# Will this change to a Trainium2 kernel pass its check?

The kernel runs 3 model parts in a row (ditl, santa, persimmon) on the 8 cores of one Trainium2 chip. It is written with Tile and Bass and kept as a source tree under src/, which a build step joins into one file. The check builds it, runs it in the instruction-level simulator with the race detector on, and compares the outputs with a reference. The source before the change passes.

## The change

~~~diff
--- a/src/ditl/layer.py
+++ b/src/ditl/layer.py
@@ -33,7 +33,6 @@
         ln.first(env, m)
         exchange.gather(cc, 0, m.z0[:], m.part0[:], "R i f -> S R (i f)")
         exchange.gather(cc, 1, m.xs0[:], m.xt0[:], "R p k i -> S p R k i")
-        exchange.settle(env, m.xt0)
         exchange.gather(cc, 2, m.xs1[:], m.xt1[:], "R p k i -> S p R k i")
         consts.build_rest(env)
         qkv.prepare(env, m)
--- a/src/persimmon/layer.py
+++ b/src/persimmon/layer.py
@@ -26,7 +26,7 @@
     weights.out(env)
 def norm(env):
     m, c = env.santa, env.persimmon
-    steps = {1: lambda s: ln.level(env, c, s, m.y12, m.pairs32), 3: lambda s: ln.run(env, c, s)}
+    steps = {0: lambda s: ln.level(env, c, s, m.y12, m.pairs32), 2: lambda s: ln.run(env, c, s)}
     return lambda s, n: steps[n](s) if n in steps else None
 def share(env, cc, slot):
     exchange.gather(cc, slot, env.persimmon.hs[:], env.persimmon.h[:], "R p k i -> S p R k i")
@@ -36,7 +36,7 @@
     return exchange.from_cores(cc, slot, (5, 6, 7), [xr[16 * i : 16 * i + 16, :] for i in range(3)], src, [xr[:]])
 def project(env):
     proj.collect(env, env.persimmon)
-    return lambda s: proj.run(env, env.persimmon, s)
+    return lambda s, n: proj.run(env, env.persimmon, s) if n == 1 else None
 def rotate(env):
     turns.run(env, env.persimmon)
 def base(env):
@@ -44,22 +44,24 @@
 def score(env):
     m, placed = env.persimmon, []
     steps = {
-        1: lambda s: placed.append(turns.place(env, m, s)),
-        2: lambda s: (placed.pop()(), scores.part(env, m, s, 0)),
-        3: lambda s: (scores.part(env, m, s, 1), scores.part(env, m, s, 2)),
+        0: lambda s: placed.append(turns.place(env, m, s)),
+        1: lambda s: (placed.pop()(), scores.part(env, m, s, 0)),
+        2: lambda s: (scores.part(env, m, s, 1), scores.part(env, m, s, 2)),
     }
     return lambda s, n: steps[n](s) if n in steps else None
 def maxima(env):
     softmax.maxima(env, env.persimmon)
-def exponents(env):
-    return lambda s, n: softmax.exponents(env, env.persimmon, s) if n == 2 else None
 def weigh(env):
-    softmax.spread(env, env.persimmon)
-    steps = {0: (values.sums, values.first), 1: (values.rest,), 2: (values.mixes,)}
+    m = env.persimmon
     def step(s, n):
-        for f in steps.get(n, ()):
-            f(env, env.persimmon, s)
+        if n == 1:
+            softmax.exponents(env, m, s)
+            softmax.spread(env, m, s)
+        if n == 3:
+            values.sums(env, m, s)
     return step
+def weigh_rest(env):
+    values.run(env, env.persimmon)
 def mix(env, cc, slot):
     exchange.gather(cc, slot, env.persimmon.mixes[:], env.persimmon.mix[:], "R p k t -> S p R k t")
 def output(env, cc, slot):
--- a/src/persimmon/softmax.py
+++ b/src/persimmon/softmax.py
@@ -17,13 +17,13 @@
 def exponents(env, m, s):
     s.act.up(env.nc.scalar.activation(m.p9[:], m.e9[:], ACT.Exp, scale=cfg.SCALE))
     s.free(s.act, m.p9, m.e9)
-def spread(env, m):
+def spread(env, m, s):
     nc, c = env.nc, env.consts
-    with section(env, "c_spread") as s:
-        wide = m.p9[:, :, 0:8].unsqueeze(3).broadcast_to([128, 24, 8, 8])
-        for half in range(2):
-            g = slice(12 * half, 12 * half + 12)
-            s.dve.up(nc.vector.tensor_tensor(out=m.px[:, g, 0:8, :], in0=wide[:, g], in1=c.eight[:].unsqueeze(1).unsqueeze(1).broadcast_to([128, 12, 8, 8]), op=MUL))
-        s.dve.up(nc.vector.tensor_tensor(out=m.px[:, :, 8, :], in0=m.p9[:, :, 8:9].broadcast_to([128, 24, 8]), in1=c.first8[:].unsqueeze(1).broadcast_to([128, 24, 8]), op=MUL))
-        s.free(s.dve, m.p9, m.px, c.eight, c.first8)
+    nc.vector.wait_ge(s.act.sem, s.act.n)
+    wide = m.p9[:, :, 0:8].unsqueeze(3).broadcast_to([128, 24, 8, 8])
+    for half in range(2):
+        g = slice(12 * half, 12 * half + 12)
+        s.dve.up(nc.vector.tensor_tensor(out=m.px[:, g, 0:8, :], in0=wide[:, g], in1=c.eight[:].unsqueeze(1).unsqueeze(1).broadcast_to([128, 12, 8, 8]), op=MUL))
+    s.dve.up(nc.vector.tensor_tensor(out=m.px[:, :, 8, :], in0=m.p9[:, :, 8:9].broadcast_to([128, 24, 8]), in1=c.first8[:].unsqueeze(1).broadcast_to([128, 24, 8]), op=MUL))
+    s.free(s.dve, m.p9, m.px, c.eight, c.first8)
 
--- a/src/persimmon/values.py
+++ b/src/persimmon/values.py
@@ -1,6 +1,9 @@
+from src.common import warm
+from src.common.section import section
 from src.common.types import ADD, BF16, MUL
 def sums(env, m, s):
     nc, c, a = env.nc, env.consts, env.arena
+    nc.tensor.wait_ge(s.dve.sem, s.dve.n)
     ps, turned = a.bank(0), a.bank(2).bitcast(BF16)[0:64, 0:192]
     for h in range(4):
         nc.tensor.transpose(turned[:, 48 * h : 48 * h + 48], m.v[:, h, :], c.ident[0:48, 0:48])
@@ -15,7 +18,8 @@
     by_head = lambda ap: ap.rearrange("p (h b) -> p b h", h=4)
     by_pair = lambda ap: ap.rearrange("p (b h) -> p b h", h=4)
     s.dve.up(nc.vector.tensor_tensor(out=by_pair(m.vp[:]), in0=by_head(turned), in1=by_pair(m.vp[:]), op=MUL))
-    s.free(s.pe, m.v, c.ident, c.ones)
+    s.free(s.pe, m.v, m.px, c.ident, c.ones)
+    s.free(s.dve, m.rec, m.vp, *a.banks(0, 2))
 def part(env, m, s, j):
     nc, o, v = env.nc, env.arena.bank(1), env.stream.get(f"c_v{j}")
     for g in range(8 * j, 8 * j + 8):
@@ -24,19 +28,22 @@
             last = nc.tensor.matmul(o[:, 16 * g : 16 * g + 16], v[:, g % 8, i * 128 : (i + 1) * 128], rhs, start=i == 0, stop=i == 3)
     s.pe.up(last)
     s.free(s.pe, v, m.px, env.arena.psum[1])
-def first(env, m, s):
-    part(env, m, s, 0)
-def rest(env, m, s):
-    nc, o = env.nc, env.arena.bank(1)
-    for j in (1, 2):
-        part(env, m, s, j)
-    nc.vector.wait_ge(s.pe.sem, s.pe.n)
-    for rows in (slice(0, 64), slice(64, 128)):
-        src = o[rows, 0:384].rearrange("p (g k n) -> p g k n", k=2, n=8)[:, :, rows.start // 64, :]
-        s.dve.up(nc.vector.tensor_tensor(out=m.u[rows].rearrange("p (g n) -> p g n", n=8), in0=src, in1=m.rec[rows].rearrange("p (g n) -> p g n", n=8), op=MUL))
-    nc.vector.wait_ge(s.dve.sem, s.dve.n)
-    s.dve.up(nc.vector.tensor_tensor(out=m.u[0:64], in0=m.u[0:64], in1=m.vp[:], op=ADD))
-    s.free(s.dve, m.rec, m.vp, *env.arena.banks(0))
+def run(env, m):
+    nc, c, o = env.nc, env.consts, env.arena.bank(1)
+    with section(env, "c_values", 0) as s:
+        for j in range(3):
+            part(env, m, s, j)
+        nc.vector.wait_ge(s.pe.sem, s.pe.n)
+        for rows in (slice(0, 64), slice(64, 128)):
+            src = o[rows, 0:384].rearrange("p (g k n) -> p g k n", k=2, n=8)[:, :, rows.start // 64, :]
+            s.dve.up(nc.vector.tensor_tensor(out=m.u[rows].rearrange("p (g n) -> p g n", n=8), in0=src, in1=m.rec[rows].rearrange("p (g n) -> p g n", n=8), op=MUL))
+        nc.vector.wait_ge(s.dve.sem, s.dve.n)
+        s.dve.up(nc.vector.tensor_tensor(out=m.u[0:64], in0=m.u[0:64], in1=m.vp[:], op=ADD))
+        for _ in range(4):
+            warm.one(env, 2)
+        mixes(env, m, s)
+        s.free(s.pe, c.ones, c.blocks)
+        s.free(s.dve, m.rec, m.vp, *env.arena.banks(0))
 def mixes(env, m, s):
     nc, c, out = env.nc, env.consts, env.arena.bank(3)[:, 0:96]
     nc.tensor.wait_ge(s.dve.sem, s.dve.n)
--- a/src/santa/attention.py
+++ b/src/santa/attention.py
@@ -1,3 +1,4 @@
+from src.common import warm
 from src.common.section import section
 from src.common.types import ACT, AX, BF16, MAX
 from src.santa import qkv
@@ -70,16 +71,6 @@
         self.last[i] = s.dve.up(nc.vector.tensor_copy(mix[:, h, 128 * (t % 3) : 128 * (t % 3) + 128], bank))
         if i == self.n - 1:
             s.free(s.dve, mix)
-    def gather_values(self):
-        self.values = qkv.values(self.env, self.m, self.s, 7)
-        self.busy[7] = (self.s.dve, self.values)
-    def later_queries(self, h, b):
-        env, m, s = self.env, self.m, self.s
-        self.claim(b)
-        self.busy[b] = (s.act, qkv.queries(env, m, s, 1, h, b))
-        if h:
-            s.free(s.pe, m.xs1, m.wf)
-            s.free(s.act, m.bias)
     def project(self, *banks):
         for b in banks:
             self.nc.tensor.wait_ge(self.s.dve.sem, self.last[2 * (self.products.at // 4) + 1 - self.first])
@@ -100,10 +91,25 @@
         s.free(s.act, *banks(0, 2), at=a.weighed[n - 1])
         s.free(s.act, m.q, m.p, m.nm, m.sums, m.rec, m.mixq)
 def early(env, m, products):
+    def values(a):
+        a.values = qkv.values(env, m, a.s, 7)
+        a.busy[7] = (a.s.dve, a.values)
+    def keep_warm(a):
+        for _ in range(2):
+            warm.one(env, 6)
+        a.s.free(a.s.pe, env.consts.ones, env.consts.blocks)
     part(env, m, "b_attention0", 0, 0, 6, products, {
-        1: lambda a: a.gather_values(), 3: lambda a: a.later_queries(0, 1), 4: lambda a: a.later_queries(1, 3),
+        1: values, 2: keep_warm, 3: keep_warm, 4: keep_warm,
         5: lambda a: a.project(6, 7), 6: lambda a: a.project(1, 3), 7: lambda a: a.project(6, 7), 8: lambda a: a.project(1, 3), 9: lambda a: a.project(6, 7, 1, 3),
     })
-def late(env, m, products):
-    part(env, m, "b_attention1", 1, 6, 6, products, {i: lambda a: a.project(6, 7) for i in (5, 6, 7, 8)})
+def late(env, m, products, second):
+    def level(a):
+        second.spread(a.s)
+        second.level(a.s, bank=6)
+    def turn(a):
+        a.nc.tensor.wait_ge(a.s.dve.sem, a.s.dve.n)
+        second.turn(a.s, (6, 7))
+        a.busy.update({6: (a.s.dve, a.s.dve.n), 7: (a.s.act, a.s.act.n)})
+    part(env, m, "b_attention1", 1, 6, 6, products, {
+        0: level, 3: turn, **{i: lambda a: a.project(6, 7) for i in (5, 6, 7, 8)}, 9: lambda a: a.project(6, 7, 1, 3)})
 
--- a/src/santa/ffn.py
+++ b/src/santa/ffn.py
@@ -10,15 +10,13 @@
     return ((m.h2s0a, m.h2s0b), (m.h2s1a, m.h2s1b))[g]
 def weights(env, n, k):
     return env.stream.get(f"b_up{n // 2}")[:, k, n % 2 * 128 : n % 2 * 128 + 128]
-def up_first(env, m, bias, between):
+def up_first(env, m, bias):
     nc, a = env.nc, env.arena
     with section(env, "b_up0", 0) as s:
         for ks in (FIRST, SECOND):
             for n in range(4):
                 for k in ks:
                     last = nc.tensor.matmul(a.bank(4 + n)[:, 0:384], weights(env, n, k), moving(m, 0, k), start=k == FIRST[0], stop=k == SECOND[-1])
-                if ks is FIRST and n == 1:
-                    between(s)
                 if ks is SECOND:
                     nc.scalar.wait_ge(s.pe.sem, s.pe.up(last))
                     s.act.up(gelu(env, m, s, 0, n, a.bank(4 + n), bias))
@@ -69,23 +67,24 @@
         s.free(s.pe, *hids, *ws)
         s.free(s.act, part, at=out)
     return part
-def add_up(env, m, g, t, which, b, stats=None, go=False):
+def add_up(env, m, s, g, t, b, stats=None, go=False):
     nc, a, z, y, x1 = env.nc, env.arena, getattr(m, f"z{t}"), getattr(m, f"y{g}{t}"), (m.x10, m.x11)[g]
+    for pair in range(2):
+        ps, cols = a.bank(b + pair), slice(512 * pair, 512 * pair + 512)
+        for h in range(2):
+            at = 512 * (pair + 2 * h)
+            last = nc.tensor.matmul(ps[64 * h : 64 * h + 64], env.consts.fold[:, 48 * t : 48 * t + 64], z[:, at : at + 512], start=True, stop=True)
+        if go and pair:
+            env.stream.go(nc.tensor)
+        nc.vector.wait_ge(s.pe.sem, s.pe.up(last))
+        n = s.dve.up(nc.vector.tensor_tensor(out=y[:, cols], in0=ps, in1=x1[:, cols], op=ADD))
+        if stats is not None:
+            nc.vector.wait_ge(s.dve.sem, n)
+            s.dve.up(nc.vector.bn_stats(out=stats[:, 6 * pair : 6 * pair + 6], in_=y[:, cols]))
+            s.free(s.dve, stats)
+    s.free(s.dve, *a.banks(b, b + 1), y, x1)
+    s.free(s.pe, z, env.consts.fold)
+def sums(env, m, g, t, which, b, go=False):
     with section(env, f"b_sum{g}{t}", which) as s:
-        for pair in range(2):
-            ps, cols = a.bank(b + pair), slice(512 * pair, 512 * pair + 512)
-            for h in range(2):
-                at = 512 * (pair + 2 * h)
-                last = nc.tensor.matmul(ps[64 * h : 64 * h + 64], env.consts.fold[:, 48 * t : 48 * t + 64], z[:, at : at + 512], start=True, stop=True)
-            if go and pair:
-                env.stream.go(nc.tensor)
-            nc.vector.wait_ge(s.pe.sem, s.pe.up(last))
-            n = s.dve.up(nc.vector.tensor_tensor(out=y[:, cols], in0=ps, in1=x1[:, cols], op=ADD))
-            if stats is not None:
-                nc.vector.wait_ge(s.dve.sem, n)
-                s.dve.up(nc.vector.bn_stats(out=stats[:, 6 * pair : 6 * pair + 6], in_=y[:, cols]))
-                s.free(s.dve, stats)
-        s.free(s.dve, *a.banks(b, b + 1), y, x1)
-        s.free(s.pe, z, env.consts.fold)
-    return y
+        add_up(env, m, s, g, t, b, go=go)
 
--- a/src/santa/layer.py
+++ b/src/santa/layer.py
@@ -41,29 +41,21 @@
         attention.early(env, m, products)
         for t in range(3):
             give(cc, 3 + t, m, 0, t)
-        attention.late(env, m, products)
-        for t in range(2):
+        qkv.later(env, m)
+        sums(env, 0, 0, (6, 7))
+        attention.late(env, m, products, second(env, 0))
+        share(env, cc, 9, 0)
+        for t in range(3):
             give(cc, 6 + t, m, 1, t)
-        banks = iter((1, 3, 1, 3))
-        norm(env, 0, lambda s, busy: products.one(s, next(banks), busy))
-        give(cc, 8, m, 1, 2)
-        share(env, cc, 9, 0)
-        env.second = norm(env, 1, lambda s, busy: [warm.one(env, 3) for _ in range(2)])
-def norm(env, g, idle):
-    m, c, x = env.santa, env.consts, env.ditl.y
-    second, busy = ln.Second(env, m, g, (c.power3, c.power4)[g], [env.pack_b.at[n][0] for n in ("g_m", "b_m")]), {}
-    with section(env, f"b_x1{g}", 0) as s:
-        out.add(env, m, s, g, 0, x)
-    with section(env, f"b_ln2{g}", 1) as s:
-        out.add(env, m, s, g, 1, x)
-        second.spread(s)
-        second.level(s, lambda: idle(s, busy))
-        if g == 0:
-            env.nc.tensor.wait_ge(s.dve.sem, s.dve.n)
-            second.turn(s)
-        else:
-            s.free(s.pe, c.ones, c.blocks, *env.arena.banks(2))
-    return second
+        env.stream.sent(m.po10, m.po11, m.po12)
+        weights.down(env, range(4))
+def sums(env, g, which, banks):
+    with section(env, f"b_x1{g}", which) as s:
+        for pair in range(2):
+            out.add(env, env.santa, s, g, pair, env.ditl.y, banks[pair])
+def second(env, g):
+    c, at = env.consts, env.pack_b.at
+    return ln.Second(env, env.santa, g, (c.power3, c.power4)[g], [at[n][0] for n in ("g_m", "b_m")])
 def share(env, cc, slot, g):
     m = env.santa
     for i, part in enumerate("ab"):
@@ -72,40 +64,44 @@
         if i == 0:
             exchange.settle(env, src)
 def up_half(env):
-    tc, m, stream, per = env.tc, env.santa, env.stream, env.persimmon
-    b_up = env.pack_b.at["b_up"][0]
+    tc, m, c, stream, per = env.tc, env.santa, env.consts, env.stream, env.persimmon
+    b_up, one = env.pack_b.at["b_up"][0], second(env, 1)
+    ffn.up_first(env, m, b_up)
+    sums(env, 1, 2, (1, 3))
     landing = [t[:] for t in ffn.tokens(m, 1)] + [env.y0_all[:, :, :], m.z0[:], m.z1[:], m.z2[:], per.hs[:]]
+    def level(s):
+        one.spread(s)
+        one.level(s)
+    ffn.up(env, m, 0, 2, b_up, level)
     with tc.collective(replica_groups=ALL, shared_outs=landing, sems=7) as cc:
-        ffn.up_first(env, m, b_up, env.second.turn)
+        with section(env, "b_ln2", 1) as s:
+            one.turn(s)
         share(env, cc, 0, 1)
+        stream.sent(m.h21a, m.h21b)
         persimmon.coefficients(env)
-        stream.sent(m.h21a, m.h21b)
-        weights.down(env, range(4))
+        persimmon_weights.keys(env, (0,))
+        ffn.up(env, m, 0, 3, b_up)
+        stream.pause()
         ditl.finish(env, cc, 2)
         for part in range(4):
             ffn.up(env, m, 1, part, b_up)
             stream.pause()
-            if part == 0:
-                persimmon_weights.keys(env, (0,))
+            if part < 3:
+                persimmon.load_projection(env, part)
             else:
-                persimmon.load_projection(env, part - 1)
+                persimmon.load_values(env, (0,))
             if part in (1, 2):
                 out.add_bias(env, m, part - 1, 6, 2)
         down(env, cc, 3, 1, 2, 0, persimmon.turn_first_keys(env))
         ditl.store(env, 0, 1)
-        persimmon.load_values(env, (0,))
-        down(env, cc, 4, 1, 0, 1)
+        persimmon.load_values(env, (1,))
+        down(env, cc, 4, 1, 0, 1, lambda s, n: ffn.add_up(env, m, s, 1, 2, 4, per.work) if n == 2 else None)
         ditl.store(env, 2, 3)
-        persimmon.load_values(env, (1,))
-        ffn.add_up(env, m, 1, 2, 2, 4, per.work)
+        persimmon.load_values(env, (2,))
         down(env, cc, 5, 1, 1, 0, persimmon.norm(env), [lambda: persimmon.share(env, cc, 6)])
-        ditl.store(env, 4, 5)
-        persimmon.load_values(env, (2,))
-        ffn.add_up(env, m, 1, 0, 2, 6)
-        ffn.up(env, m, 0, 2, b_up)
-        stream.pause()
-        ditl.store(env, 6, 7)
-        ffn.add_up(env, m, 1, 1, 2, 6)
+        ditl.store(env, 4, 5, 6, 7)
+        ffn.sums(env, m, 1, 0, 2, 4)
+        ffn.sums(env, m, 1, 1, 2, 2)
 def down(env, cc, slot, g, t, which, between=None, ahead=()):
     m = env.santa
     part = ffn.down(env, m, g, t, which, between)
@@ -127,23 +123,22 @@
     tc, m, c, stream = env.tc, env.santa, env.persimmon, env.stream
     landing = [c.xr[:], c.mixes[:], c.ys[:], m.z0[:], m.z1[:], m.z2[:]] + [y[:, :, :, :] for y in env.y1]
     with tc.collective(replica_groups=ALL, shared_outs=landing, sems=12) as cc:
-        ffn.up(env, m, 0, 3, env.pack_b.at["b_up"][0], persimmon.project(env))
-        stream.pause()
+        down(env, cc, 4, 0, 0, 1, persimmon.project(env))
         persimmon.rotate(env)
         exchange.switch(env, persimmon.share_rows(env, cc, 0), *(to_core_0(env, cc, 1 + t, 1, t) for t in (2, 0, 1)))
         store(env, 5, 3, 4)
         persimmon.load_output(env)
-        down(env, cc, 4, 0, 0, 0, persimmon.score(env))
+        down(env, cc, 5, 0, 1, 0, persimmon.score(env))
         persimmon.base(env)
         persimmon.maxima(env)
-        down(env, cc, 5, 0, 1, 1, persimmon.exponents(env))
-        ffn.add_up(env, m, 0, 0, 2, 4)
+        ffn.sums(env, m, 0, 0, 2, 4)
         exchange.switch(env, to_core_0(env, cc, 6, 0, 0))
-        down(env, cc, 7, 0, 2, 0, persimmon.weigh(env), [lambda: persimmon.mix(env, cc, 8)])
+        down(env, cc, 7, 0, 2, 1, persimmon.weigh(env))
+        persimmon.weigh_rest(env)
+        persimmon.mix(env, cc, 8)
         store(env, 0)
-        ffn.add_up(env, m, 0, 1, 2, 4)
-        warm.up(env, 10, 2, 1)
-        ffn.add_up(env, m, 0, 2, 0, 4, go=True)
+        ffn.sums(env, m, 0, 1, 2, 4)
+        ffn.sums(env, m, 0, 2, 1, 4, go=True)
         last = persimmon.output(env, cc, 11)
         exchange.switch(env, to_core_0(env, cc, 9, 0, 1), to_core_0(env, cc, 10, 0, 2), last)
         stream.pause()
--- a/src/santa/ln.py
+++ b/src/santa/ln.py
@@ -28,22 +28,22 @@
     def spread(self, s):
         norm.aggregate(self.nc, s, self.w, 2)
         s.free(s.dve, self.m.work)
-    def level(self, s, idle=lambda: None):
+    def level(self, s, idle=lambda: None, bank=0):
         m, c, g = self.m, self.env.consts, self.g
         x1, xn = ((m.x10, m.xn20), (m.x11, m.xn21))[g]
-        norm.level(self.nc, s, xn[:], norm.chunks(x1), self.w, 2, cfg.EPS, c.minus_half, self.power, m.pairs32, self.env.arena.bank(0), idle)
+        norm.level(self.nc, s, xn[:], norm.chunks(x1), self.w, 2, cfg.EPS, c.minus_half, self.power, m.pairs32, self.env.arena.bank(bank), idle)
         s.free(s.pe, m.pairs32)
-        s.free(s.dve, x1, xn, m.work, self.power, *self.env.arena.banks(0))
+        s.free(s.dve, x1, xn, m.work, self.power, *self.env.arena.banks(bank))
         s.free(s.pool, self.power, c.minus_half)
-    def turn(self, s):
+    def turn(self, s, banks=(0, 2)):
         nc, m, c, a, g = self.nc, self.m, self.env.consts, self.env.arena, self.g
         xn, first, second = ((m.xn20, m.h20a, m.h20b), (m.xn21, m.h21a, m.h21b))[g]
-        for b, ks in ((0, range(0, 5)), (2, range(5, 8))):
-            tiles = [a.bank(b).bitcast(BF16)[:, 128 * i : 128 * i + 128] for i in range(len(ks))]
+        for b, ks in enumerate((range(0, 5), range(5, 8))):
+            tiles = [a.bank(banks[b]).bitcast(BF16)[:, 128 * i : 128 * i + 128] for i in range(len(ks))]
             for dst, k in zip(tiles, ks):
                 last = nc.tensor.transpose(dst, xn[:, 128 * k : 128 * k + 128], c.ident[:])
             n = s.pe.up(last)
-            (nc.vector, nc.scalar)[b // 2].wait_ge(s.pe.sem, n)
+            (nc.vector, nc.scalar)[b].wait_ge(s.pe.sem, n)
             for src, k in zip(tiles, ks):
                 for h in range(2):
                     tile = k + 8 * h
@@ -54,6 +54,6 @@
                     else:
                         s.act.up(nc.scalar.activation(out, src[:, 64 * h : 64 * h + 48], ACT.Identity, bias=shift, scale=gain))
         s.free(s.pe, xn, c.ident)
-        s.free(s.dve, first, m.cols, *a.banks(0))
-        s.free(s.act, second, m.cols, *a.banks(2))
+        s.free(s.dve, first, m.cols, *a.banks(banks[0]))
+        s.free(s.act, second, m.cols, *a.banks(banks[1]))
 
--- a/src/santa/out.py
+++ b/src/santa/out.py
@@ -31,8 +31,8 @@
             count, n = busy[b]
             self.env.nc.tensor.wait_ge(count.sem, n)
         busy[b] = self.run(s, b, dve=False)
-def add(env, m, s, g, pair, x):
-    nc, c, b = env.nc, env.consts, 4 + 2 * (1 - g) + pair
+def add(env, m, s, g, pair, x, b):
+    nc, c = env.nc, env.consts
     ps, own, cols = env.arena.bank(b), slice(64 * g, 64 * g + 64), slice(512 * pair, 512 * pair + 512)
     nc.tensor.matmul(ps, m.pairs16[own], x[own, cols], start=True, stop=False, skip_group_check=True)
     halves = [(h, slice(64 * h, 64 * h + 48)) for h in range(2)]
--- a/src/santa/plan.py
+++ b/src/santa/plan.py
@@ -41,8 +41,8 @@
     "x11": ([128, 1024], F32, A + 16 * KB),
     "xn20": ([128, 1024], BF16, A + 20 * KB),
     "xn21": ([128, 1024], BF16, A + 22 * KB),
-    **{f"h2{g}a": ([128, 10, 48], BF16, A + 24 * KB + 1536 * g) for g in range(2)},
-    **{f"h2{g}b": ([128, 6, 48], BF16, A + 24 * KB + 1536 * g + 960) for g in range(2)},
+    **{f"h2{g}a": ([128, 10, 48], BF16, A + (6, 24)[g] * KB) for g in range(2)},
+    **{f"h2{g}b": ([128, 6, 48], BF16, A + (6, 24)[g] * KB + 960) for g in range(2)},
     "h2s1a": ([128, 8, 10, 48], BF16, A + 40 * KB),
     "h2s1b": ([128, 8, 6, 48], BF16, A + 47 * KB + 512),
     "h2s0a": ([128, 8, 10, 48], BF16, A + 52 * KB),
--- a/src/santa/qkv.py
+++ b/src/santa/qkv.py
@@ -42,6 +42,13 @@
                 s.dve.up(nc.vector.tensor_copy(by_tiles(dst[:, g * 384 : (g + 1) * 384]), src))
             s.free(s.dve, dst)
         s.free(s.dve, m.kvs)
+def later(env, m):
+    with section(env, "b_q1", 1) as s:
+        for h in range(2):
+            queries(env, m, s, 1, h, 4 + h)
+            s.free(s.act, *env.arena.banks(4 + h))
+        s.free(s.pe, m.xs1, m.wf)
+        s.free(s.act, m.q, m.bias)
 def values(env, m, s, b):
     nc, ps = env.nc, env.arena.bank(b).bitcast(BF16)[:, 0:768]
     for t in range(6):
~~~

## Review

The change moves santa, persimmon and ditl stages between sections and drops one exchange.settle. Which files make up src/, so that the placement code can be located?

~~~text
$ wc -l src/*
     1 src/NAME
   206 src/build.py
    28 src/common/arena.py
     6 src/common/bias.py
    15 src/common/columns.py
    58 src/common/consts.py
    10 src/common/env.py
    50 src/common/exchange.py
    18 src/common/groups.py
    53 src/common/norm.py
    26 src/common/section.py
    40 src/common/stream.py
     5 src/common/tokens.py
    15 src/common/types.py
    17 src/common/warm.py
     5 src/common/weights.py
    85 src/ditl/attention.py
     6 src/ditl/config.py
    54 src/ditl/ffn.py
    82 src/ditl/layer.py
    37 src/ditl/ln.py
    64 src/ditl/mod.py
    35 src/ditl/out.py
    72 src/ditl/pipeline.py
    48 src/ditl/plan.py
    94 src/ditl/qkv.py
    17 src/ditl/weights.py
    24 src/main.py
     5 src/persimmon/config.py
    23 src/persimmon/keys.py
    71 src/persimmon/layer.py
    25 src/persimmon/ln.py
    15 src/persimmon/out.py
    43 src/persimmon/plan.py
    25 src/persimmon/prepare.py
    23 src/persimmon/proj.py
    49 src/persimmon/rotate.py
    18 src/persimmon/scores.py
    28 src/persimmon/softmax.py
    50 src/persimmon/values.py
    13 src/persimmon/weights.py
   108 src/santa/attention.py
     5 src/santa/config.py
    90 src/santa/ffn.py
    39 src/santa/fold.py
   153 src/santa/layer.py
    58 src/santa/ln.py
    67 src/santa/out.py
    56 src/santa/plan.py
    51 src/santa/qkv.py
    13 src/santa/weights.py
     9 src/schedule.py
  2208 total
~~~

The listing showed 2208 lines in all, with a plan.py in each of the three part folders. What does src/santa/plan.py place at A + 6 KB, where the change puts h20a and h20b, and which tiles share those bytes?

~~~text
$ cat -n src/santa/plan.py | sed -n '1,56p'
1	from src.common.types import BF16, F32, KB
2	A = 4 * KB
3	T = A + 196 * KB
4	SLOTS = [A + (100 + 8 * i) * KB for i in range(12)]
5	ROWS = lambda at: ([128, 2048], BF16, at)
6	TABLE = {
7	    "wf": ([128, 8, 512], BF16, A + 44 * KB),
8	    "ga": ([128, 2, 2, 8], BF16, A + 58 * KB + 512),
9	    "ga32": ([128, 2, 2, 8], F32, A + 58 * KB + 576),
10	    "fold": ([128, 2, 256], F32, A + 59 * KB),
11	    "rows": ([44, 128], BF16, A + 43 * KB),
12	    "cols": ([128, 44], F32, T + 6688),
13	    "bias": ([128, 4], F32, T + 6880),
14	    "work": ([128, 64], F32, A + 8 * KB),
15	    "brow": ([128, 1024], BF16, A),
16	    "xn": ([128, 1024], BF16, A + 6 * KB),
17	    **{f"xt{g}": ([128, 8, 48], BF16, A + 40 * KB + 768 * g) for g in range(2)},
18	    "xs0": ([128, 8, 8, 48], BF16, A + 12 * KB),
19	    "xs1": ([128, 8, 8, 48], BF16, A + 18 * KB),
20	    "kv": ([128, 2, 96], BF16, A + 42 * KB),
21	    "kvs": ([128, 8, 2, 96], BF16, A + 64 * KB),
22	    "q": ([128, 2, 768], BF16, A + 28 * KB),
23	    "kt": ([128, 768], BF16, A + 31 * KB),
24	    "vt": ([128, 768], BF16, A + 32 * KB + 512),
25	    "v": ([128, 6, 128], BF16, A + 34 * KB),
26	    "p": ([128, 3, 768], BF16, A + 35 * KB + 512),
27	    "pt": ([128, 2, 768], BF16, A + 24 * KB),
28	    "mixq": ([128, 2, 128], BF16, A + 5 * KB),
29	    "nm": ([128, 12], F32, A + 5 * KB + 512),
30	    "sums": ([128, 12], F32, A + 5 * KB + 576),
31	    "rec": ([128, 12], F32, A + 5 * KB + 640),
32	    "mix0": ([128, 2, 384], BF16, A + 3 * KB + 512),
33	    "mix1": ([128, 2, 384], BF16, A + 2 * KB),
34	    "pairs32": ([128, 128], F32, A + 27 * KB),
35	    "pairs16": ([128, 128], BF16, A + 27 * KB + 512),
36	    "po00": ROWS(SLOTS[5]), "po01": ROWS(SLOTS[5] + 4 * KB), "po02": ROWS(SLOTS[6]),
37	    "po10": ROWS(SLOTS[6] + 4 * KB), "po11": ROWS(SLOTS[9]), "po12": ROWS(SLOTS[9] + 4 * KB),
38	    "zo00": ROWS(SLOTS[10]), "zo01": ROWS(SLOTS[10] + 4 * KB), "zo02": ROWS(SLOTS[11]),
39	    "zo10": ROWS(SLOTS[11] + 4 * KB), "zo11": ROWS(SLOTS[8]), "zo12": ROWS(SLOTS[8] + 4 * KB),
40	    "x10": ([128, 1024], F32, A + 12 * KB),
41	    "x11": ([128, 1024], F32, A + 16 * KB),
42	    "xn20": ([128, 1024], BF16, A + 20 * KB),
43	    "xn21": ([128, 1024], BF16, A + 22 * KB),
44	    **{f"h2{g}a": ([128, 10, 48], BF16, A + 24 * KB + 1536 * g) for g in range(2)},
45	    **{f"h2{g}b": ([128, 6, 48], BF16, A + 24 * KB + 1536 * g + 960) for g in range(2)},
46	    "h2s1a": ([128, 8, 10, 48], BF16, A + 40 * KB),
47	    "h2s1b": ([128, 8, 6, 48], BF16, A + 47 * KB + 512),
48	    "h2s0a": ([128, 8, 10, 48], BF16, A + 52 * KB),
49	    "h2s0b": ([128, 8, 6, 48], BF16, A + 59 * KB + 512),
50	    **{f"hid{g}{i}": ([128, 2, 384], BF16, A + (28 + 6 * g) * KB + 1536 * i) for g in range(2) for i in range(4)},
51	    **{f"part1{t}": ROWS(A + (40 + 4 * t) * KB) for t in range(3)},
52	    **{f"part0{t}": ROWS(A + (52 + 4 * t) * KB) for t in range(3)},
53	    **{f"z{t}": ROWS(A + (64 + 4 * t) * KB) for t in range(3)},
54	    **{f"y1{t}": ([128, 1024], BF16, A + (10, 24, 0)[t] * KB) for t in range(3)},
55	    **{f"y0{t}": ([128, 1024], BF16, SLOTS[3] + 2 * t * KB) for t in range(3)},
56	}
~~~

The table put xn at A + 6 KB to A + 8 KB and work at A + 8 KB, so the new h20a and h20b share bytes with xn. How do the stream's get, go, sent and pause order weight loads in its slots?

~~~text
$ cat -n src/common/stream.py | sed -n '1,40p'
1	from src.common.types import BF16, KB
2	SLOT = 8 * KB
3	SLOTS = 12
4	RING = 104 * KB
5	CACHE = 80 * KB
6	class Stream:
7	    def __init__(self, env):
8	        self.env, self.loads = env, {}
9	        self.sems = [env.tc.alloc_semaphore(f"slot{i}") for i in range(SLOTS + 3)]
10	        self.gate, self.held = env.tc.alloc_semaphore("gate"), 0
11	        self.paused = env.tc.alloc_semaphore("paused")
12	    def behind(self, *sources):
13	        sp = self.env.nc.sync
14	        with self.env.tc.tile_critical(name="behind", done={(self.paused, 1): [t[:] for t in sources]}):
15	            sp.clobber_nop([sp.lower_ap(t[:]) for t in sources])
16	            sp.nop().then_inc(self.paused, 1)
17	    def sent(self, *sources):
18	        self.held += 1
19	        self.behind(*sources)
20	    def pause(self):
21	        self.held += 1
22	        with self.env.tc.tile_critical(name="pause", done={(self.paused, 1): []}):
23	            self.env.nc.sync.wait_ge(self.gate, self.held)
24	            self.env.nc.sync.nop().then_inc(self.paused, 1)
25	    def close(self):
26	        self.behind(*{t.name: t for t in self.loads.values()}.values())
27	    def go(self, engine):
28	        engine.nop().then_inc(self.gate, 1)
29	    def load(self, name, shape, srcs, slot):
30	        at = RING + slot * SLOT if slot < SLOTS else CACHE + (slot - SLOTS) * SLOT
31	        t = self.env.arena.place(f"w_{name}", shape, BF16, at)
32	        parts, done, sem = srcs(t), {}, self.sems[slot]
33	        with self.env.tc.tile_critical(name=f"load_{name}", done=done):
34	            for view, src in parts:
35	                self.env.nc.sync.dma_start(out=view, in_=src).then_inc(sem, 16)
36	            done[(sem, 16 * len(parts))] = [t[:]]
37	        self.loads[name] = t
38	        return t
39	    def get(self, name):
40	        return self.loads[name]
~~~

Stream.sent and Stream.pause both raise held, the pause waits for the gate count to reach held, and go alone raises the gate. What does the second half of santa/layer.py order after the up_half stage before the change?

~~~text
$ cat -n src/santa/layer.py | sed -n '81,153p'
81	        persimmon.coefficients(env)
82	        stream.sent(m.h21a, m.h21b)
83	        weights.down(env, range(4))
84	        ditl.finish(env, cc, 2)
85	        for part in range(4):
86	            ffn.up(env, m, 1, part, b_up)
87	            stream.pause()
88	            if part == 0:
89	                persimmon_weights.keys(env, (0,))
90	            else:
91	                persimmon.load_projection(env, part - 1)
92	            if part in (1, 2):
93	                out.add_bias(env, m, part - 1, 6, 2)
94	        down(env, cc, 3, 1, 2, 0, persimmon.turn_first_keys(env))
95	        ditl.store(env, 0, 1)
96	        persimmon.load_values(env, (0,))
97	        down(env, cc, 4, 1, 0, 1)
98	        ditl.store(env, 2, 3)
99	        persimmon.load_values(env, (1,))
100	        ffn.add_up(env, m, 1, 2, 2, 4, per.work)
101	        down(env, cc, 5, 1, 1, 0, persimmon.norm(env), [lambda: persimmon.share(env, cc, 6)])
102	        ditl.store(env, 4, 5)
103	        persimmon.load_values(env, (2,))
104	        ffn.add_up(env, m, 1, 0, 2, 6)
105	        ffn.up(env, m, 0, 2, b_up)
106	        stream.pause()
107	        ditl.store(env, 6, 7)
108	        ffn.add_up(env, m, 1, 1, 2, 6)
109	def down(env, cc, slot, g, t, which, between=None, ahead=()):
110	    m = env.santa
111	    part = ffn.down(env, m, g, t, which, between)
112	    for f in ahead:
113	        f()
114	    exchange.scatter(cc, slot, getattr(m, f"z{t}")[:], part[:], "R (S i) f -> S (R i) f", i=16)
115	    env.stream.sent(part)
116	def to_core_0(env, cc, slot, g, t):
117	    y, rows = getattr(env.santa, f"y{g}{t}"), (slice(16 * t + 64 * h, 16 * t + 64 * h + 16) for h in range(2))
118	    whole = env.y1[3 * g + t]
119	    return exchange.to_core_0(cc, slot, [([whole[h, r] for r in range(8)], y[at, :]) for h, at in enumerate(rows)], [whole[:, :, :, :]])
120	def store(env, *tiles):
121	    for tile in tiles:
122	        with exchange.on_core_0(env):
123	            rows = env.outs[1][128 * tile : 128 * tile + 128, :]
124	            for h in range(2):
125	                env.nc.sync.dma_start(out=rows[:, 1024 * h : 1024 * h + 1024].rearrange("(r i) f -> r i f", i=16), in_=env.y1[tile][h])
126	def down_half(env):
127	    tc, m, c, stream = env.tc, env.santa, env.persimmon, env.stream
128	    landing = [c.xr[:], c.mixes[:], c.ys[:], m.z0[:], m.z1[:], m.z2[:]] + [y[:, :, :, :] for y in env.y1]
129	    with tc.collective(replica_groups=ALL, shared_outs=landing, sems=12) as cc:
130	        ffn.up(env, m, 0, 3, env.pack_b.at["b_up"][0], persimmon.project(env))
131	        stream.pause()
132	        persimmon.rotate(env)
133	        exchange.switch(env, persimmon.share_rows(env, cc, 0), *(to_core_0(env, cc, 1 + t, 1, t) for t in (2, 0, 1)))
134	        store(env, 5, 3, 4)
135	        persimmon.load_output(env)
136	        down(env, cc, 4, 0, 0, 0, persimmon.score(env))
137	        persimmon.base(env)
138	        persimmon.maxima(env)
139	        down(env, cc, 5, 0, 1, 1, persimmon.exponents(env))
140	        ffn.add_up(env, m, 0, 0, 2, 4)
141	        exchange.switch(env, to_core_0(env, cc, 6, 0, 0))
142	        down(env, cc, 7, 0, 2, 0, persimmon.weigh(env), [lambda: persimmon.mix(env, cc, 8)])
143	        store(env, 0)
144	        ffn.add_up(env, m, 0, 1, 2, 4)
145	        warm.up(env, 10, 2, 1)
146	        ffn.add_up(env, m, 0, 2, 0, 4, go=True)
147	        last = persimmon.output(env, cc, 11)
148	        exchange.switch(env, to_core_0(env, cc, 9, 0, 1), to_core_0(env, cc, 10, 0, 2), last)
149	        stream.pause()
150	        store(env, 1)
151	        stream.close()
152	        store(env, 2)
153	        persimmon.finish(env)
~~~

What do santa/ffn.py up, up_first and down read, write and free, and where do they call go?

~~~text
$ cat -n src/santa/ffn.py | sed -n '1,73p'
1	from src.common.groups import Groups
2	from src.common.section import section
3	from src.common.types import ACT, ADD
4	from src.santa import config as cfg
5	FIRST, SECOND = [*range(0, 5), *range(8, 13)], [*range(5, 8), *range(13, 16)]
6	def moving(m, g, k):
7	    a, b = tokens(m, g)
8	    return a[:, :, FIRST.index(k), :] if k in FIRST else b[:, :, SECOND.index(k), :]
9	def tokens(m, g):
10	    return ((m.h2s0a, m.h2s0b), (m.h2s1a, m.h2s1b))[g]
11	def weights(env, n, k):
12	    return env.stream.get(f"b_up{n // 2}")[:, k, n % 2 * 128 : n % 2 * 128 + 128]
13	def up_first(env, m, bias, between):
14	    nc, a = env.nc, env.arena
15	    with section(env, "b_up0", 0) as s:
16	        for ks in (FIRST, SECOND):
17	            for n in range(4):
18	                for k in ks:
19	                    last = nc.tensor.matmul(a.bank(4 + n)[:, 0:384], weights(env, n, k), moving(m, 0, k), start=k == FIRST[0], stop=k == SECOND[-1])
20	                if ks is FIRST and n == 1:
21	                    between(s)
22	                if ks is SECOND:
23	                    nc.scalar.wait_ge(s.pe.sem, s.pe.up(last))
24	                    s.act.up(gelu(env, m, s, 0, n, a.bank(4 + n), bias))
25	                    s.free(s.act, *a.banks(4 + n))
26	                    if n % 2:
27	                        s.free(s.act, getattr(m, f"hid0{n // 2}"))
28	        env.stream.go(nc.tensor)
29	        s.free(s.pe, *tokens(m, 0), *(env.stream.get(f"b_up{j}") for j in range(2)))
30	        s.free(s.act, m.cols)
31	def gelu(env, m, s, g, n, bank, bias):
32	    out = getattr(m, f"hid{g}{n // 2}")[:, n % 2, :].rearrange("p (t s i) -> p s t i", t=3, s=8)
33	    return env.nc.scalar.activation(out, bank[:, 0:384].rearrange("p (s t i) -> p s t i", s=8, t=3), ACT.Gelu_apprx_tanh, bias=m.cols[:, bias + n : bias + n + 1])
34	def up(env, m, g, part, bias, between=None):
35	    nc, a = env.nc, env.arena
36	    with section(env, f"b_up{g}{part}", part % 2) as s:
37	        groups = Groups(env, s, (4, 5))
38	        for n in (2 * part, 2 * part + 1):
39	            def matmuls(bank):
40	                for k in range(cfg.KT):
41	                    last = nc.tensor.matmul(bank[:, 0:384], weights(env, n, k), moving(m, g, k), start=k == 0, stop=k == cfg.KT - 1)
42	                return last
43	            groups.run(matmuls, (nc.scalar, s.act, lambda bank: [gelu(env, m, s, g, n, bank, bias)]))
44	            s.free(s.act, a.psum[4 + n % 2])
45	            if between and n % 2 == 0:
46	                between(s)
47	        if g == 0 and part == 3:
48	            nc.scalar.preload_act_table(ACT.Exp)
49	        env.stream.go(nc.tensor)
50	        s.free(s.pe, *tokens(m, g), env.stream.get(f"b_up{part}"))
51	        s.free(s.act, getattr(m, f"hid{g}{part}"), m.cols)
52	def down(env, m, g, t, which, between=None):
53	    nc, a, hids, part = env.nc, env.arena, [getattr(m, f"hid{g}{i}") for i in range(4)], getattr(m, f"part{g}{t}")
54	    ws = [env.stream.get(f"b_down{j}") for j in range(4)]
55	    with section(env, f"b_down{g}{t}", which) as s:
56	        groups = Groups(env, s, (6, 7))
57	        for nb in range(4):
58	            cols = slice(nb * 512, (nb + 1) * 512)
59	            def matmuls(bank):
60	                for k in range(cfg.HID):
61	                    last = nc.tensor.matmul(bank, hids[k // 2][:, k % 2, t * 128 : (t + 1) * 128], ws[k // 2][:, k % 2, cols], start=k == 0, stop=k == cfg.HID - 1)
62	                return last
63	            groups.run(matmuls, (nc.scalar, s.act, lambda bank: [nc.scalar.copy(part[:, cols], bank)]))
64	            s.free(s.act, a.psum[6 + nb % 2])
65	            out = s.act.n
66	            if between:
67	                between(s, nb)
68	        env.stream.go(nc.tensor)
69	        s.free(s.pe, *hids, *ws)
70	        s.free(s.act, part, at=out)
71	    return part
72	def add_up(env, m, g, t, which, b, stats=None, go=False):
73	    nc, a, z, y, x1 = env.nc, env.arena, getattr(m, f"z{t}"), getattr(m, f"y{g}{t}"), (m.x10, m.x11)[g]
~~~

The gate count in the change was matched on the printed lines up to the down stages, with hazards open on banks 6 and 7 and xn20 over xs1. Which banks and tiles does the santa attention use and free, and how does its busy table guard a reused bank?

~~~text
$ cat -n src/santa/attention.py | sed -n '1,80p'
1	from src.common.section import section
2	from src.common.types import ACT, AX, BF16, MAX
3	from src.santa import qkv
4	ITEMS = [(t, h) for t in range(6) for h in (0, 1)]
5	class Attention:
6	    def __init__(self, env, m, s, first, n, products):
7	        self.env, self.m, self.s, self.nc, self.c, self.first, self.n, self.products = env, m, s, env.nc, env.consts, first, n, products
8	        zero = [0] * (n + 5)
9	        self.maxed, self.weighed, self.turned, self.out, self.mixed, self.normed, self.back, self.last = (list(zero) for _ in range(8))
10	        self.values = 0
11	        self.busy = {}
12	    def item(self, i):
13	        return ITEMS[self.first + i]
14	    def column(self, t, i):
15	        return t[:, self.first + i : self.first + i + 1]
16	    def claim(self, *banks):
17	        for b in banks:
18	            if b in self.busy:
19	                count, n = self.busy.pop(b)
20	                self.nc.tensor.wait_ge(count.sem, n)
21	    def scores(self, i):
22	        nc, m, s, c, (t, h) = self.nc, self.m, self.s, self.c, self.item(i)
23	        first, n = 2 * (i % 2), (t + 1) * 128
24	        pair, banks = self.env.arena.bank(first, 2), range(first, first + 1 + (n > 512))
25	        q = m.q[:, h, t * 128 : (t + 1) * 128]
26	        self.claim(*banks)
27	        for lo in range(0, n, 512):
28	            hi, bank = min(lo + 512, n), pair[:, lo // 512, :]
29	            last = nc.tensor.matmul(bank[:, : hi - lo], q, m.kt[:, lo:hi], start=True, stop=hi < n)
30	        last = nc.tensor.matmul(bank[:, n - 128 - lo : n - lo], c.ident[:], c.causal_t[:], start=False, stop=True)
31	        nc.vector.wait_ge(s.pe.sem, s.pe.up(last))
32	        flat = pair.rearrange("p b f -> p (b f)")[:, :n]
33	        self.maxed[i] = s.dve.up(nc.vector.tensor_reduce(out=self.column(m.nm, i), in_=flat, axis=AX, op=MAX, negate=True))
34	    def weigh(self, i):
35	        nc, m, s, n, first = self.nc, self.m, self.s, (self.item(i)[0] + 1) * 128, 2 * (i % 2)
36	        flat = self.env.arena.bank(first, 2).rearrange("p b f -> p (b f)")[:, :n]
37	        nc.scalar.wait_ge(s.dve.sem, self.maxed[i])
38	        nc.scalar.wait_ge(s.pe.sem, self.turned[i - 3])
39	        self.weighed[i] = s.act.up(nc.scalar.activation(m.p[:, i % 3, :n], flat, ACT.Exp, bias=self.column(m.nm, i), accum_out=self.column(m.sums, i)))
40	        self.busy.update({b: (s.act, self.weighed[i]) for b in range(first, first + 1 + (n > 512))})
41	    def turn(self, i):
42	        nc, m, s, c, n = self.nc, self.m, self.s, self.c, (self.item(i)[0] + 1) * 128
43	        bank = self.env.arena.bank(4 + i % 2).bitcast(BF16)
44	        nc.tensor.wait_ge(s.act.sem, self.weighed[i])
45	        nc.tensor.wait_ge(s.dve.sem, self.last[i - 2])
46	        for j in range(0, n, 128):
47	            last = nc.tensor.transpose(bank[:, j : j + 128], m.p[:, i % 3, j : j + 128], c.ident[:])
48	        self.turned[i] = s.pe.up(last)
49	        nc.vector.wait_ge(s.act.sem, self.weighed[i])
50	        s.dve.up(nc.vector.reciprocal(self.column(m.rec, i), self.column(m.sums, i)))
51	        nc.vector.wait_ge(s.pe.sem, self.turned[i])
52	        self.out[i] = s.dve.up(nc.vector.tensor_copy(m.pt[:, i % 2, :n], bank[:, :n]))
53	    def mix(self, i):
54	        nc, m, s, t = self.nc, self.m, self.s, self.item(i)[0]
55	        bank = self.env.arena.bank(4 + i % 2)[:, 384:512]
56	        nc.tensor.wait_ge(s.dve.sem, max(self.out[i], self.values))
57	        for j in range(t + 1):
58	            last = nc.tensor.matmul(bank, m.pt[:, i % 2, j * 128 : (j + 1) * 128], m.v[:, j, :], start=j == 0, stop=j == t)
59	        self.mixed[i] = s.pe.up(last)
60	        nc.scalar.wait_ge(s.pe.sem, self.mixed[i])
61	        nc.scalar.wait_ge(s.dve.sem, self.out[i])
62	        self.normed[i] = s.act.up(nc.scalar.activation(m.mixq[:, i % 2, :], bank, ACT.Copy, scale=self.column(m.rec, i)))
63	    def finish(self, i):
64	        nc, m, s, c, (t, h) = self.nc, self.m, self.s, self.c, self.item(i)
65	        bank = self.env.arena.bank(4 + i % 2).bitcast(BF16)[:, 0:128]
66	        nc.tensor.wait_ge(s.act.sem, self.normed[i])
67	        self.back[i] = s.pe.up(nc.tensor.transpose(bank, m.mixq[:, i % 2, :], c.ident[:]))
68	        nc.vector.wait_ge(s.pe.sem, self.back[i])
69	        mix = (m.mix0, m.mix1)[t // 3]
70	        self.last[i] = s.dve.up(nc.vector.tensor_copy(mix[:, h, 128 * (t % 3) : 128 * (t % 3) + 128], bank))
71	        if i == self.n - 1:
72	            s.free(s.dve, mix)
73	    def gather_values(self):
74	        self.values = qkv.values(self.env, self.m, self.s, 7)
75	        self.busy[7] = (self.s.dve, self.values)
76	    def later_queries(self, h, b):
77	        env, m, s = self.env, self.m, self.s
78	        self.claim(b)
79	        self.busy[b] = (s.act, qkv.queries(env, m, s, 1, h, b))
80	        if h:
~~~

What does the rest of santa/attention.py's part function free and claim at the section's end?

~~~text
$ cat -n src/santa/attention.py | sed -n '80,108p'
80	        if h:
81	            s.free(s.pe, m.xs1, m.wf)
82	            s.free(s.act, m.bias)
83	    def project(self, *banks):
84	        for b in banks:
85	            self.nc.tensor.wait_ge(self.s.dve.sem, self.last[2 * (self.products.at // 4) + 1 - self.first])
86	            self.claim(b)
87	            self.busy[b] = self.products.run(self.s, b)
88	def part(env, m, name, which, first, n, products, between):
89	    c = env.consts
90	    with section(env, name, which) as s:
91	        a = Attention(env, m, s, first, n, products)
92	        for i in range(n + 4):
93	            for step, at in ((a.finish, i - 4), (a.scores, i), (a.mix, i - 3), (a.turn, i - 2), (a.weigh, i)):
94	                if 0 <= at < n:
95	                    step(at)
96	            between.get(i, lambda a: None)(a)
97	        banks = env.arena.banks
98	        s.free(s.pe, m.q, m.kt, m.v, m.p, m.pt, m.mixq, c.ident, c.causal_t)
99	        s.free(s.dve, m.v, m.sums, m.rec, m.pt, *banks(4, 5))
100	        s.free(s.act, *banks(0, 2), at=a.weighed[n - 1])
101	        s.free(s.act, m.q, m.p, m.nm, m.sums, m.rec, m.mixq)
102	def early(env, m, products):
103	    part(env, m, "b_attention0", 0, 0, 6, products, {
104	        1: lambda a: a.gather_values(), 3: lambda a: a.later_queries(0, 1), 4: lambda a: a.later_queries(1, 3),
105	        5: lambda a: a.project(6, 7), 6: lambda a: a.project(1, 3), 7: lambda a: a.project(6, 7), 8: lambda a: a.project(1, 3), 9: lambda a: a.project(6, 7, 1, 3),
106	    })
107	def late(env, m, products):
108	    part(env, m, "b_attention1", 1, 6, 6, products, {i: lambda a: a.project(6, 7) for i in (5, 6, 7, 8)})
~~~

What do santa/ln.py's Second.spread, level and turn read, write and wait for, and which counts do they wait on?

~~~text
$ cat -n src/santa/ln.py | sed -n '1,58p'
1	from src.common import norm, warm
2	from src.common.section import section
3	from src.common.types import ACT, ADD, BF16, MUL
4	from src.santa import config as cfg
5	from src.santa import out
6	def halves(ap):
7	    return ap.rearrange("p k (g i) -> p g k i", g=2)[:, :, :, 0:48]
8	def first(env, m, x):
9	    nc, c, a = env.nc, env.consts, env.arena
10	    with section(env, "b_ln1") as s:
11	        ready = norm.normalise(nc, s, m.xn[:], norm.chunks(x), m.work, 3, cfg.EPS, c.minus_half, c.power2, idle=warm.pace(env, 7))[-1]
12	        banks = norm.places(env, 0, 8)
13	        one, two = norm.turn(nc, s, banks, [m.xn[:, k:1024:8] for k in range(8)], c.ident[:], [ready] * 2)
14	        for i, (eng, up, n, lo, hi, copy) in enumerate(((nc.vector, s.dve, one, 0, 5, nc.vector.tensor_copy), (nc.scalar, s.act, two, 5, 8, nc.scalar.copy))):
15	            eng.wait_ge(s.pe.sem, n)
16	            src = halves(a.bank(i).bitcast(BF16)[:, 0 : (hi - lo) * 128].rearrange("p (k t) -> p k t", k=hi - lo))
17	            for g, xt in enumerate((m.xt0, m.xt1)):
18	                up.up(copy(xt[:, lo:hi, :], src[:, g]))
19	                s.free(up, xt)
20	        nc.scalar.preload_act_table(ACT.Exp)
21	        s.free(s.dve, x, m.xn, m.work, c.power2, *a.banks(0))
22	        s.free(s.act, *a.banks(0))
23	        s.free(s.pe, c.ident, m.xn, c.ones, c.blocks, *a.banks(7))
24	        s.free(s.pool, c.power2, c.minus_half)
25	class Second:
26	    def __init__(self, env, m, g, power, cols):
27	        self.env, self.m, self.g, self.nc, self.w, self.power, self.cols = env, m, g, env.nc, out.work(m, g), power, cols
28	    def spread(self, s):
29	        norm.aggregate(self.nc, s, self.w, 2)
30	        s.free(s.dve, self.m.work)
31	    def level(self, s, idle=lambda: None):
32	        m, c, g = self.m, self.env.consts, self.g
33	        x1, xn = ((m.x10, m.xn20), (m.x11, m.xn21))[g]
34	        norm.level(self.nc, s, xn[:], norm.chunks(x1), self.w, 2, cfg.EPS, c.minus_half, self.power, m.pairs32, self.env.arena.bank(0), idle)
35	        s.free(s.pe, m.pairs32)
36	        s.free(s.dve, x1, xn, m.work, self.power, *self.env.arena.banks(0))
37	        s.free(s.pool, self.power, c.minus_half)
38	    def turn(self, s):
39	        nc, m, c, a, g = self.nc, self.m, self.env.consts, self.env.arena, self.g
40	        xn, first, second = ((m.xn20, m.h20a, m.h20b), (m.xn21, m.h21a, m.h21b))[g]
41	        for b, ks in ((0, range(0, 5)), (2, range(5, 8))):
42	            tiles = [a.bank(b).bitcast(BF16)[:, 128 * i : 128 * i + 128] for i in range(len(ks))]
43	            for dst, k in zip(tiles, ks):
44	                last = nc.tensor.transpose(dst, xn[:, 128 * k : 128 * k + 128], c.ident[:])
45	            n = s.pe.up(last)
46	            (nc.vector, nc.scalar)[b // 2].wait_ge(s.pe.sem, n)
47	            for src, k in zip(tiles, ks):
48	                for h in range(2):
49	                    tile = k + 8 * h
50	                    out = second[:, k - 5 + 3 * h, :] if b else first[:, k + 5 * h, :]
51	                    gain, shift = (m.cols[:, i + tile : i + tile + 1] for i in self.cols)
52	                    if b == 0:
53	                        s.dve.up(nc.vector.tensor_scalar(out=out, in0=src[:, 64 * h : 64 * h + 48], scalar1=gain, scalar2=shift, op0=MUL, op1=ADD))
54	                    else:
55	                        s.act.up(nc.scalar.activation(out, src[:, 64 * h : 64 * h + 48], ACT.Identity, bias=shift, scale=gain))
56	        s.free(s.pe, xn, c.ident)
57	        s.free(s.dve, first, m.cols, *a.banks(0))
58	        s.free(s.act, second, m.cols, *a.banks(2))
~~~

The late attention's level and turn on banks 6 and 7 are closed by the new turn's wait on the DVE count, line 86's claim and the waits of ln.py line 46; xn20 over xs1 is open. What do the santa/qkv.py queries and values functions wait for and free, which the change now calls from new places?

~~~text
$ cat -n src/santa/qkv.py | sed -n '1,51p'
1	from src.common.section import section
2	from src.common.types import ACT, BF16
3	from src.santa import config as cfg
4	def keys_values(env, m):
5	    nc, a = env.nc, env.arena
6	    with section(env, "b_kv", 1) as s:
7	        for i in range(2):
8	            ps = a.bank(4 + i)[:, 0:96]
9	            for g, xt in enumerate((m.xt0, m.xt1)):
10	                for k in range(8):
11	                    last = nc.tensor.matmul(ps[:, 48 * g : 48 * g + 48], m.wf[:, k, 256 + 128 * i : 384 + 128 * i], xt[:, k, :], start=k == 0, stop=k == 7)
12	            n, bias = s.pe.up(last), m.bias[:, 2 + i : 3 + i]
13	            (nc.vector, nc.scalar)[i].wait_ge(s.pe.sem, n)
14	            if i == 0:
15	                s.dve.up(nc.vector.tensor_scalar_add(m.kv[:, i, :], ps, bias))
16	            else:
17	                s.act.up(nc.scalar.activation(m.kv[:, i, :], ps, ACT.Identity, bias=bias))
18	        s.free(s.pe, m.wf, m.xt0, m.xt1)
19	        s.free(s.dve, m.kv, m.bias, *a.banks(4))
20	        s.free(s.act, m.kv, m.bias, *a.banks(5))
21	def by_tiles(ap):
22	    return ap.rearrange("p (j r i) -> p r j i", j=3, r=8)
23	def queries(env, m, s, g, h, b):
24	    nc, xs, bank = env.nc, (m.xs0, m.xs1)[g], env.arena.bank(b)[:, 0:384]
25	    for k in range(8):
26	        last = nc.tensor.matmul(bank, m.wf[:, k, h * 128 : (h + 1) * 128], xs[:, :, k, :], start=k == 0, stop=k == 7)
27	    nc.scalar.wait_ge(s.pe.sem, s.pe.up(last))
28	    out, src = by_tiles(m.q[:, h, g * 384 : (g + 1) * 384]), bank.rearrange("p (r j i) -> p r j i", r=8, j=3)
29	    return s.act.up(nc.scalar.activation(out, src, ACT.Identity, bias=m.bias[:, h : h + 1], scale=cfg.SCALE))
30	def first(env, m):
31	    nc, a = env.nc, env.arena
32	    with section(env, "b_q0") as s:
33	        for h in range(2):
34	            queries(env, m, s, 0, h, 4 + h)
35	            s.free(s.act, *a.banks(4 + h))
36	        s.free(s.pe, m.xs0, m.wf)
37	        s.free(s.act, m.q, m.bias)
38	    with section(env, "b_order", 1) as s:
39	        for i, dst in enumerate((m.kt, m.vt)):
40	            for g in range(2):
41	                src = m.kvs[:, :, i, g * 48 : (g + 1) * 48].rearrange("p r (j i) -> p r j i", j=3)
42	                s.dve.up(nc.vector.tensor_copy(by_tiles(dst[:, g * 384 : (g + 1) * 384]), src))
43	            s.free(s.dve, dst)
44	        s.free(s.dve, m.kvs)
45	def values(env, m, s, b):
46	    nc, ps = env.nc, env.arena.bank(b).bitcast(BF16)[:, 0:768]
47	    for t in range(6):
48	        last = nc.tensor.transpose(ps[:, t * 128 : (t + 1) * 128], m.vt[:, t * 128 : (t + 1) * 128], env.consts.ident[:])
49	    nc.vector.wait_ge(s.pe.sem, s.pe.up(last))
50	    s.free(s.pe, m.vt)
51	    return s.dve.up(nc.vector.tensor_copy(m.v[:], ps.rearrange("p (t f) -> p t f", t=6)))
~~~

h20a and h20b end 7680 bytes past A, below A + 8 KB. Which PSUM banks does proj.run use, now that it sits in a down section holding banks 6 and 7?

~~~text
$ cat -n src/persimmon/proj.py | sed -n '1,23p'
1	from src.common.types import ADD
2	from src.persimmon import config as cfg
3	def collect(env, m):
4	    env.nc.vector.tensor_copy(m.h48[:].rearrange("p k (c i) -> p c k i", c=3), m.hs[:, 5:8])
5	def run(env, m, s):
6	    nc, a, c = env.nc, env.arena, env.consts
7	    wq, wk, wv = (env.stream.get(f"c_w{n}") for n in "qkv")
8	    q, k, v = a.bank(2)[0:48, 0:256], a.bank(2)[0:48, 256:512], a.bank(3)[64:112, 0:256]
9	    nc.tensor.matmul(v, c.ones[0:1, 0:48], m.bias[0:1, 2, :], start=True, stop=False)
10	    for i in range(cfg.KT):
11	        nc.tensor.matmul(q, m.h48[:, i, :], wq[:, i, :], start=i == 0, stop=i == cfg.KT - 1)
12	        last = nc.tensor.matmul(v, m.h48[:, i, :], wv[:, i, :], start=False, stop=i == cfg.KT - 1)
13	    nc.scalar.wait_ge(s.pe.sem, s.pe.up(last))
14	    s.act.up(nc.scalar.copy(m.v[:].rearrange("p h d -> p (h d)"), v))
15	    s.free(s.pe, wq, wv, c.ones)
16	    for i in range(cfg.KT):
17	        last = nc.tensor.matmul(k, m.h48[:, i, :], wk[:, i, :], start=i == 0, stop=i == cfg.KT - 1)
18	    nc.vector.wait_ge(s.pe.sem, s.pe.up(last))
19	    dst, both = m.qkv[:].rearrange("p i h d -> p (i h d)"), a.bank(2)[0:48, :]
20	    s.dve.up(nc.vector.tensor_tensor(out=dst, in0=both, in1=m.bias[:, 0:2].rearrange("p i f -> p (i f)"), op=ADD))
21	    s.free(s.pe, m.h48, m.bias, wk)
22	    s.free(s.act, m.v, *a.banks(2))
23	    s.free(s.dve, m.qkv, m.bias, *a.banks(2))
~~~

proj.py line 8 showed banks 2 and 3, outside the down banks 6 and 7. Which slots do the keys, projections and values fill, given that keys 0 now precedes b_up group 1?

~~~text
$ grep -rnE 'slot=|slots\b|SLOTS\[|y0_all|y1 = |y1\.append|CACHE|stream\.load' src
src/ditl/layer.py:76:    exchange.switch(env, exchange.to_core_0(cc, slot, [([env.y0_all[r] for r in range(8)], m.y[:])], [env.y0_all[:, :, :]]))
src/ditl/layer.py:82:            env.nc.sync.dma_start(out=rows, in_=env.y0_all[:, p : p + 16, :])
src/ditl/weights.py:4:    env.stream.load(f"a_mod{part}", [128, cols.stop - cols.start], lambda t: [(t[:], env.ins["ditl_w_mod"][:, cols])], slot=(0, 6)[part])
src/ditl/weights.py:5:def rows(env, name, slots, js=None):
src/ditl/weights.py:6:    for j in js if js is not None else range(len(slots)):
src/ditl/weights.py:7:        env.stream.load(f"a_{name}{j}", [128, 4, 1024], lambda t, j=j: [(t[:], tiled(env.ins[f"ditl_w_{name}"], 4 * j, 4))], slot=slots[j])
src/ditl/weights.py:9:    env.stream.load("a_qkv", [128, 3, 8, 128], lambda t: [(t[:, i], env.ins[f"ditl_w_{n}"].rearrange("(p k) c -> p k c", k=8)) for i, n in enumerate("qkv")], slot=2)
src/ditl/weights.py:15:        env.stream.load(f"a_up{j}", [128, 8, 512], lambda t, part=part: [(t[:], tiled(env.ins["ditl_w_up"], 0, 8, part))], slot=(10, 11, 0, 1, 2, 3, 4, 5)[j])
src/common/stream.py:5:CACHE = 80 * KB
src/common/stream.py:30:        at = RING + slot * SLOT if slot < SLOTS else CACHE + (slot - SLOTS) * SLOT
src/common/env.py:9:        self.y0_all = self.nc.dram_tensor("y0_all", [8, 128, 1024], BF16)
src/common/env.py:10:        self.y1 = [self.nc.dram_tensor(f"y1_{t}", [2, 8, 16, 1024], BF16) for t in range(6)]
src/santa/layer.py:77:    landing = [t[:] for t in ffn.tokens(m, 1)] + [env.y0_all[:, :, :], m.z0[:], m.z1[:], m.z2[:], per.hs[:]]
src/santa/plan.py:36:    "po00": ROWS(SLOTS[5]), "po01": ROWS(SLOTS[5] + 4 * KB), "po02": ROWS(SLOTS[6]),
src/santa/plan.py:37:    "po10": ROWS(SLOTS[6] + 4 * KB), "po11": ROWS(SLOTS[9]), "po12": ROWS(SLOTS[9] + 4 * KB),
src/santa/plan.py:38:    "zo00": ROWS(SLOTS[10]), "zo01": ROWS(SLOTS[10] + 4 * KB), "zo02": ROWS(SLOTS[11]),
src/santa/plan.py:39:    "zo10": ROWS(SLOTS[11] + 4 * KB), "zo11": ROWS(SLOTS[8]), "zo12": ROWS(SLOTS[8] + 4 * KB),
src/santa/plan.py:55:    **{f"y0{t}": ([128, 1024], BF16, SLOTS[3] + 2 * t * KB) for t in range(3)},
src/santa/weights.py:3:    ins, load, shape = env.ins, env.stream.load, dict(p=128, k=8)
src/santa/weights.py:4:    load("b_kv", [128, 2, 2, 8, 128], lambda t: [(t[:, i], ins[n].rearrange("(h p k) c -> p h k c", **shape)) for i, n in enumerate(("santa_w_k", "santa_w_v"))], slot=8)
src/santa/weights.py:5:    load("b_q", [128, 2, 8, 256], lambda t: [(t[:], ins["santa_w_q"].rearrange("(h p k) c -> p h k c", **shape))], slot=9)
src/santa/weights.py:7:    env.stream.load("b_o", [128, 2, 2048], lambda t: [(t[:], tiled(env.ins["santa_w_o"], 0, 2))], slot=7)
src/santa/weights.py:10:        env.stream.load(f"b_up{j}", [128, 16, 256], lambda t, j=j: [(t[:], tiled(env.ins["santa_w_up"], 0, 16, (256 * j, 256 * j + 256)))], slot=j)
src/santa/weights.py:13:        env.stream.load(f"b_down{j}", [128, 2, 2048], lambda t, j=j: [(t[:], tiled(env.ins["santa_w_down"], 2 * j, 2))], slot=4 + j)
src/persimmon/plan.py:22:    "ys": ([48, 8, 256], BF16, SLOTS[9]),
src/persimmon/weights.py:4:        env.stream.load(f"c_k{j}", [128, 8, 512], lambda t, j=j: [(t[:], w[:, 8 * j : 8 * j + 8, :])], slot=12 + j)
src/persimmon/weights.py:8:        env.stream.load(f"c_v{j}", [128, 8, 512], lambda t, j=j: [(t[:], w[:, 8 * j : 8 * j + 8, :])], slot=(8, 0, 1)[j])
src/persimmon/weights.py:11:    env.stream.load(f"c_w{n}", [128, 16, 256], lambda t: [(t[:], env.ins[f"persimmon_w_{n}"].rearrange("(p k) c -> p k c", k=16))], slot=9 + i)
src/persimmon/weights.py:13:    env.stream.load("c_o", [128, 16, 256], lambda t: [(t[:], env.ins["persimmon_w_o"].rearrange("(k p) c -> p k c", p=128))], slot=10)
~~~

The weights file puts key load c_k0 in slot 12, and common/stream.py line 30 with CACHE puts that slot at 80 KB to 88 KB of the slab. The change loads it before ditl.finish sends ditl's y; the old order loaded it after. Does src/ditl/plan.py place y, or another tile, in those bytes?

~~~text
$ cat -n src/ditl/plan.py | sed -n '1,48p'
1	from src.common.types import BF16, F32, KB
2	A = 4 * KB
3	TABLE = {
4	    "x": ([128, 1024], BF16, A),
5	    "x1": ([128, 1024], F32, A + 2 * KB),
6	    "xn": ([128, 1024], BF16, A + 6 * KB),
7	    "work": ([128, 64], F32, A + 8 * KB),
8	    "own": ([128, 32], F32, A + 8 * KB + 256),
9	    "cond": ([1, 128], BF16, A + 40 * KB),
10	    "th": ([1, 128], F32, A + 41 * KB),
11	    "srow": ([1, 128], BF16, A + 42 * KB),
12	    "sc": ([128, 1], BF16, A + 8 * KB + 448),
13	    "cols": ([128, 48], F32, A + 8 * KB + 480),
14	    "bmod": ([128, 80], F32, A + 8 * KB + 672),
15	    "rows": ([80, 128], BF16, A + 9 * KB + 32),
16	    "part0": ([16, 128], BF16, A + 9 * KB + 288),
17	    "part1": ([32, 128], BF16, A + 9 * KB + 544),
18	    "y": ([128, 1024], BF16, A + 10 * KB),
19	    "pt": ([128, 2, 8, 512], BF16, A + 12 * KB),
20	    "xs0": ([128, 8, 8, 64], BF16, A + 12 * KB),
21	    "xs1": ([128, 8, 8, 64], BF16, A + 20 * KB),
22	    **{f"hid{i}": ([128, 8, 128], BF16, A + (28 + 2 * i) * KB) for i in range(4)},
23	    "wf": ([128, 3, 8, 128], BF16, A + 28 * KB),
24	    **{f"xt{g}": ([128, 8, 64], BF16, A + (34 + g) * KB) for g in range(2)},
25	    "sh": ([128, 8], BF16, A + 36 * KB),
26	    "bm1": ([128, 2, 8], BF16, A + 36 * KB + 32),
27	    "qkb": ([128, 2], F32, A + 36 * KB + 64),
28	    "b3": ([1, 3, 128], BF16, A + 36 * KB + 128),
29	    "vrow": ([1, 128], BF16, A + 36 * KB + 896),
30	    "brow": ([128, 1024], BF16, A + 76 * KB),
31	    "q": ([128, 2, 2, 8, 64], BF16, A + 44 * KB),
32	    "k": ([128, 2, 2, 8, 64], BF16, A + 48 * KB),
33	    "v": ([128, 8, 2, 65], BF16, A + 52 * KB),
34	    "mw": ([128, 4, 128], BF16, A + 54 * KB + 256),
35	    "mixq": ([128, 8, 128], BF16, A + 55 * KB + 256),
36	    "rec": ([128, 4, 4], F32, A + 57 * KB + 256),
37	    "mx": ([128, 2, 4], F32, A + 57 * KB + 320),
38	    "mix0": ([128, 512], BF16, A + 58 * KB),
39	    "mix1": ([128, 512], BF16, A + 59 * KB),
40	    "mixes": ([128, 8, 2, 64], BF16, A + 60 * KB),
41	    "h2": ([128, 8, 128], BF16, A + 62 * KB),
42	    "gate0": ([128, 1024], F32, A + 68 * KB),
43	    "gate1": ([128, 1024], F32, A + 72 * KB),
44	    "tmp": ([128, 1024], F32, A + 80 * KB),
45	    "z0": ([8, 2048], BF16, A + 84 * KB),
46	    "z1": ([8, 4096], BF16, A + 88 * KB),
47	    "bgate": ([1, 2, 1024], BF16, A + 96 * KB),
48	}
~~~

The plan put ditl's y at A + 10 KB for 2 KB and tmp at A + 80 KB, so c_k0 at 80 KB to 88 KB does not cover y; tmp's own use is not shown. persimmon/ln.py, scores.py, groups.py and warm.py stay unread. Does the changed kernel pass the check?

## Verdict

1. The change moves second norms, feed-forward stages and attention-value stages, relocates h20, and drops one settle.
2. Late attention, banks 6 and 7: the new turn waits on the DVE count, then sets busy for both; project claims them (attention.py lines 16 to 20, 83 to 87). Products 20 to 23 wait on last[5]; banks 1 and 3 carry weigh's busy entries. Closed.
3. Bytes: h20 ends 7680 bytes past A, over the finished xn; xs1 and wf are read in qkv.later before xn20 is written. Keys 0 fills 80 to 88 KB; ditl's y, still to be sent, is at A + 10 KB. Closed.
4. Gate: sent po makes held 1, sent h21 2, the pause after up(0,3) 3; go comes from up_first, up(0,2), up(0,3). Later pauses match up to 14. Closed.
5. Values: spread waits for ACT, sums for DVE, mixes for DVE; proj uses banks 2 and 3, down 6 and 7. Closed.
6. Open, weighed as likely harmless: persimmon/ln.py, scores.py, groups.py and warm.py were not read. The heaviest risk, reused banks in late attention, comes out ordered.

Forecast: passes.

## The check

~~~text
tile_stack_ditl_santa_persimmon.py: 50 modules, 2068 lines
Relative error of output 0 in the simulator: 2.409e-03
Relative error of output 1 in the simulator: 4.859e-03
Relative error of output 2 in the simulator: 5.126e-03
1 passed
~~~

## What the pass rests on

The check passed with relative errors up to 5.126e-03, so the forecast held; why it passed is not shown by that. In the change, softmax.spread and values.sums now share the b_down02 section. Does the Groups helper, used by that section, make the tensor engine wait for DVE anywhere?

~~~text
$ cat -n src/common/groups.py | sed -n '1,18p'
1	class Groups:
2	    def __init__(self, env, s, banks):
3	        self.env, self.s, self.banks, self.at = env, s, banks, 0
4	        self.freed = {b: None for b in banks}
5	    def run(self, matmuls, *outs):
6	        b = self.banks[self.at % len(self.banks)]
7	        self.at += 1
8	        for count, n in self.freed[b] or ():
9	            self.env.nc.tensor.wait_ge(count.sem, n)
10	        bank = self.env.arena.bank(b)
11	        n = self.s.pe.up(matmuls(bank))
12	        self.freed[b] = []
13	        for engine, count, f in outs:
14	            engine.wait_ge(self.s.pe.sem, n)
15	            for inst in f(bank):
16	                count.up(inst)
17	            self.freed[b].append((count, count.n))
18	        return bank
~~~

How do the changed lines of values.sums read px, and where does the wait on DVE stand?

~~~text
$ cat -n src/persimmon/values.py | sed -n '1,32p'
1	from src.common import warm
2	from src.common.section import section
3	from src.common.types import ADD, BF16, MUL
4	def sums(env, m, s):
5	    nc, c, a = env.nc, env.consts, env.arena
6	    nc.tensor.wait_ge(s.dve.sem, s.dve.n)
7	    ps, turned = a.bank(0), a.bank(2).bitcast(BF16)[0:64, 0:192]
8	    for h in range(4):
9	        nc.tensor.transpose(turned[:, 48 * h : 48 * h + 48], m.v[:, h, :], c.ident[0:48, 0:48])
10	    for i in range(9):
11	        nc.tensor.matmul(ps[:, 0:192].rearrange("p (g n) -> p g n", n=8), c.ones[:], m.px[:, :, i, :], start=i == 0, stop=i == 8)
12	    last = nc.tensor.matmul(ps[:, 192:384].rearrange("p (g n) -> p g n", n=8), c.ones[:], m.px[:, :, 8, :], start=False, stop=True, skip_group_check=True)
13	    nc.vector.wait_ge(s.pe.sem, s.pe.up(last))
14	    n = s.dve.up(nc.vector.reciprocal(m.rec[:], ps[:, 0:192]))
15	    nc.vector.wait_ge(s.dve.sem, n)
16	    n = s.dve.up(nc.vector.tensor_tensor(out=m.vp[:], in0=ps[0:64, 192:384], in1=m.rec[0:64], op=MUL))
17	    nc.vector.wait_ge(s.dve.sem, n)
18	    by_head = lambda ap: ap.rearrange("p (h b) -> p b h", h=4)
19	    by_pair = lambda ap: ap.rearrange("p (b h) -> p b h", h=4)
20	    s.dve.up(nc.vector.tensor_tensor(out=by_pair(m.vp[:]), in0=by_head(turned), in1=by_pair(m.vp[:]), op=MUL))
21	    s.free(s.pe, m.v, m.px, c.ident, c.ones)
22	    s.free(s.dve, m.rec, m.vp, *a.banks(0, 2))
23	def part(env, m, s, j):
24	    nc, o, v = env.nc, env.arena.bank(1), env.stream.get(f"c_v{j}")
25	    for g in range(8 * j, 8 * j + 8):
26	        for i in range(4):
27	            rhs = m.px[:, g, 2 * i : 2 * i + 2, :].rearrange("p k n -> p (k n)")
28	            last = nc.tensor.matmul(o[:, 16 * g : 16 * g + 16], v[:, g % 8, i * 128 : (i + 1) * 128], rhs, start=i == 0, stop=i == 3)
29	    s.pe.up(last)
30	    s.free(s.pe, v, m.px, env.arena.psum[1])
31	def run(env, m):
32	    nc, c, o = env.nc, env.consts, env.arena.bank(1)
~~~

Groups.py lines 8 and 9 make the tensor engine wait on counts of the reading engines, which santa/ffn.py line 63 showed to be scalar copies before the change, so no DVE wait comes from there. Values.py line 6 stands ahead of the px reads on lines 11 and 12. Does the kernel fail once line 6 is gone?

In b_down02, softmax.spread writes px on DVE at group 1 and values.sums reads px on the tensor engine at group 3. The Groups waits there concern scalar copies. The tensor engine's wait on the DVE count at values.py line 6 is what orders those px writes before the transposes and matmuls. Without it nothing printed orders the two accesses, so the race detector should report a RaceCondition on px between a DVE write and a tensor-engine read, even if DVE likely finishes first in time.

~~~diff
--- a/src/persimmon/values.py
+++ b/src/persimmon/values.py
@@ -3,7 +3,6 @@
 from src.common.types import ADD, BF16, MUL
 def sums(env, m, s):
     nc, c, a = env.nc, env.consts, env.arena
-    nc.tensor.wait_ge(s.dve.sem, s.dve.n)
     ps, turned = a.bank(0), a.bank(2).bitcast(BF16)[0:64, 0:192]
     for h in range(4):
         nc.tensor.transpose(turned[:, 48 * h : 48 * h + 48], m.v[:, h, :], c.ident[0:48, 0:48])
~~~

The build should succeed and the run should stop with the race detector's RaceCondition on persimmon's px, between the DVE tensor_tensor write in softmax.spread and the tensor-engine matmul read in values.sums: a data race.

~~~text
tile_stack_ditl_santa_persimmon.py: 50 modules, 2067 lines
E   concourse.bass_interp.WorkerRaceCondition: Worker process crashed during simulation: 1 (exit code 1), 3 (exit code 1), 5 (exit code 1), 8 (exit code 1)
E   Worker 1 raised bass_rust.RaceCondition: Single-core race (core 0)
E   READ(timed_kernel/c_px_2173) without proper synchronization with prior op WRITE(timed_kernel/c_px_2173) which is DVE instruction #313, but this READ is only synchronized with DVE instructions through #303.
E   Prior Instruction I-6081 : DVE TensorTensor wait:S[DMAHOSTGEN3_88]>=96 out=[dt.bfloat16@timed_kernel/c_px_2173_set:[[1728, 128], [72, 12], [1, 64]]] in=[dt.bfloat16@timed_kernel/c_p9_2186_set:[[216, 128], [9, 12], [1, 8], [0, 8]], dt.float32@timed_kernel/const_eight_201_set:[[8, 128], [0, 12], [0, 8], [1, 8]]] op=AluOpType.mult  update:S[dve1]++1 layer=timed_kernel
E   Current Instruction I-6110 :  PE Matmult out=[dt.float32@pair0_set:[[1024, 128], [1, 192]]] in=[dt.bfloat16@timed_kernel/c_px_2173_set:[[1728, 128], [72, 24], [1, 8]], dt.bfloat16@timed_kernel/const_ones_193_set:[[128, 128], [1, 128]]] start_tensor_calc=True stop_tensor_calc=False tile_size=(128, 128) tile_position=(0, 0)  layer=timed_kernel
E   Prior WRITE AP: PhysicalAccessPattern(ap=[[1728, 128], [72, 12], [1, 64]], offset=0, dtype=dt.bfloat16, dynamic_ap_info=None, memref='timed_kernel/c_px_2173', memsetref='timed_kernel/c_px_2173_set', shape_register=None, bass_ap=None)
E   Current READ AP: PhysicalAccessPattern(ap=[[1728, 128], [72, 24], [1, 8]], offset=0, dtype=dt.bfloat16, dynamic_ap_info=None, memref='timed_kernel/c_px_2173', memsetref='timed_kernel/c_px_2173_set', shape_register=None, bass_ap=None)
E   Shadow view of prior WRITE:2796
E   Shadow view of current READ:2805
E   Prior Instruction Traceback:
E     File "test_sim_stack_ditl_santa_persimmon.py", line 1161, in test_tile_stack_ditl_santa_persimmon
E       _rtest()
E     File "test_sim_stack_ditl_santa_persimmon.py", line 867, in test_tile_stack_ditl_santa_persimmon
E       _ret = tile_stack_ditl_santa_persimmon_kernel(tc, ins, outs)
E     File "src/main.py:24, in tile_stack_ditl_santa_persimmon_kernel
E       schedule__run(env)
E     File "src/schedule.py:9, in schedule__run
E       santa_layer__down_half(env)
E     File "src/santa/layer.py:136, in santa_layer__down_half
E       santa_layer__down(env, cc, 7, 0, 2, 1, persimmon_layer__weigh(env))
E     File "src/santa/layer.py:107, in santa_layer__down
E       part = santa_ffn__down(env, m, g, t, which, between)
E     File "src/santa/ffn.py:65, in santa_ffn__down
E       between(s, nb)
E     File "src/persimmon/layer.py:59, in step
E       persimmon_softmax__spread(env, m, s)
E     File "src/persimmon/softmax.py:26, in persimmon_softmax__spread
E       s.dve.up(nc.vector.tensor_tensor(out=m.px[:, g, 0:8, :], in0=wide[:, g], in1=c.eight[:].unsqueeze(1).unsqueeze(1).broadcast_to([128, 12, 8, 8]), op=common_types__MUL))
E   Current Instruction Traceback:
E     File "test_sim_stack_ditl_santa_persimmon.py", line 1161, in test_tile_stack_ditl_santa_persimmon
E       _rtest()
E     File "test_sim_stack_ditl_santa_persimmon.py", line 867, in test_tile_stack_ditl_santa_persimmon
E       _ret = tile_stack_ditl_santa_persimmon_kernel(tc, ins, outs)
E     File "src/main.py:24, in tile_stack_ditl_santa_persimmon_kernel
E       schedule__run(env)
E     File "src/schedule.py:9, in schedule__run
E       santa_layer__down_half(env)
E     File "src/santa/layer.py:136, in santa_layer__down_half
E       santa_layer__down(env, cc, 7, 0, 2, 1, persimmon_layer__weigh(env))
E     File "src/santa/layer.py:107, in santa_layer__down
...
E     File "src/persimmon/values.py:10, in persimmon_values__sums
E       nc.tensor.matmul(ps[:, 0:192].rearrange("p (g n) -> p g n", n=8), c.ones[:], m.px[:, :, i, :], start=i == 0, stop=i == 8)
E   caused by RuntimeError: in instruction I-6110: OpDebugInfo(OpDebugInfoData { op_name: None, tensorizer_id: None, filename: Some("tile_stack_ditl_santa_persimmon.py"), lineno: Some(1308), bass_funcname: Some("persimmon_values__sums"), kernel_name: Some("test_tile_stack_ditl_santa_persimmon:timed_kernel"), 
E   (The other workers' errors are in this exception's `raised`, and on stderr.)
1 failed
~~~

## Why

The change puts softmax.spread, which writes px on DVE, and values.sums, which reads px on the tensor engine, into one section, b_down02. The added tensor-engine wait on that section's DVE count, line 6 of src/persimmon/values.py, orders the read after the write. With that line the kernel passed; with that line alone removed, worker 1 raised RaceCondition on c_px: a matmul in values.sums was synchronized with DVE instructions through #303, while the write in softmax.spread was #313. The runs do not isolate the other moves, such as the bank reuse in late attention, the gate counts or the dropped settle.

In this kernel, the handover of px from spread to sums held with a section boundary between them, as before the change, or with the reader's wait on the writer's count, and raced when neither stood there.

Read before the verdict: src/santa/plan.py:1-56, src/common/stream.py:1-40, src/santa/layer.py:81-153, src/santa/ffn.py:1-73, src/santa/attention.py:1-80, src/santa/attention.py:80-108, src/santa/ln.py:1-58, src/santa/qkv.py:1-51, src/persimmon/proj.py:1-23, src/ditl/plan.py:1-48.
